# Will this change to a Trainium2 kernel pass its check?

The kernel runs 3 model parts in a row (ast, owsm, falcon3) on the 8 cores of one Trainium2 chip. It is written with Tile and Bass and kept as a source tree under src/, which a build step joins into one file. The check builds it, runs it in the instruction-level simulator with the race detector on, and compares the outputs with a reference. The source before the change passes.

## The change

~~~diff
--- a/src/ast/attend.py
+++ b/src/ast/attend.py
@@ -13,7 +13,7 @@
     for h in range(3):
         b, off, v0 = (0, Q * h, 0) if h < 2 else (1, 0, 64)
         for lo, n in Q_TILES:
-            tiles.append(Tile(a["qt"][:, b, off + lo:off + lo + n], a["kt"][:, b, :], lambda j, v0=v0: a["v"][:, j, v0:v0 + 128], n, h, lo))
+            tiles.append(Tile(a["qt"][:, b, off + lo:off + lo + n], a["kt"][:, b, :], lambda j, v0=v0: a["v"][:, j, v0:v0 + 128], n, h, lo, ready[b]))
     s.free.take(s.dve, of=["send"])
     done = []
     def finish(h, mixed, mark):
@@ -22,7 +22,6 @@
         out = sent(a)[rows, :, h // 2, :]
         done.append(s.dve.step(nc.vector.tensor_scalar(out, mixed[rows, 0:Q].rearrange("p (c t) -> p c t", c=8), project.bias(s, project.VA + h // 2, rows), None, ALU.add)))
         return done[-1]
-    s.pe.wait(*ready)
     Pipeline(s, tiles, finish).run({1: lambda: s.pe.wait(*project.values(s, relayed))})
     arrived, free = s.exchange.scatter(f"scatter_a{l}", got(a), sent(a), "R p s b t -> s p b (R t)", [done[-1]])
     s.free.give("send", free)
--- a/src/ast/config.py
+++ b/src/ast/config.py
@@ -4,5 +4,5 @@
 EXCHANGES = ["gather_a0", "scatter_a0", "gather_a1", "scatter_a1", "y0"]
 TURN_BANKS, OUT_BANKS, UP_BANKS, BIAS_BANK, WARM_BANK = (4, 5), (0, 1), (2, 3, 6, 7), 7, 6
 WARM_NORM, WARM_GATHER, WARM_SCATTER, WARM_FEED = 14, 20, 12, 8
-HOLDS = ["a0up5", "a1up5"]
+HOLDS = [("load", "a0oA"), ("load", "a0down1"), ("used", "a0up5"), ("used", "a1up5")]
 
--- a/src/ast/feed.py
+++ b/src/ast/feed.py
@@ -5,12 +5,13 @@
 from src.common.arena import T
 ACT = mybir.ActivationFunctionType
 TILES = 6
-def run(s, l, after):
+def run(s, l, after, meanwhile):
     nc, a = s.nc, s.a
     for i, b in enumerate(UP_BANKS):
         hidden.open_bank(s, b, f"a{l}b_up", 128 * TILES * i, TILES, s.rows.pick(f"a{l}b_up", T))
     warm.keep(s, TURN_BANKS[0], WARM_FEED)
     ready = norm.feed_forward(s, l, [after])
+    meanwhile()
     rhs, gelu = [a["hmine"][:, k, :] for k in range(KT)], []
     s.free.take(s.act, of=["hidt"])
     for i, b in enumerate(UP_BANKS):
--- a/src/ast/layer.py
+++ b/src/ast/layer.py
@@ -1,11 +1,15 @@
 from src.ast import attend, feed, norm, output, project
-def run(s, l, x, after, meanwhile):
+def run(s, l, x, after, others):
     got = norm.attention(s, l, x, after)
+    s.sp.wait(got)
+    others[0]()
     s.stream.release(got)
-    meanwhile()
     folded, biases = project.prepare(s, l)
     ready = project.keys_and_queries(s, l, got, folded, biases)
     arrived = attend.run(s, l, ready, project.relay(s, got))
+    if l == 0:
+        s.stream.release(arrived)
+    others[1]()
     out = output.run(s, l, arrived)
-    return feed.run(s, l, out)
+    return feed.run(s, l, out, others[2])
 
--- a/src/ast/project.py
+++ b/src/ast/project.py
@@ -8,7 +8,7 @@
 COLUMNS = {QA: ("q", 0), QB: ("q", 128), KA: ("k", 0), KB: ("k", 128), VA: ("v", 0), VB: ("v", 64)}
 PART = {"q": 0, "k": 192, "v": 384}
 def prepare(s, l):
-    w = s.stream.get(f"a{l}qkv", s.pe, s.pool)
+    w = s.stream.get(f"a{l}qkv", s.pe, s.dve)
     norm_bias = [s.cols[0].col16(f"a{l}b_a", k) for k in range(KT)]
     columns = [(f"a{l}b_{n}", lo, [w[:, k, PART[n] + lo:PART[n] + lo + 128] for k in range(KT)], norm_bias) for n, lo in COLUMNS.values()]
     _, biases = fold.bias_columns(s, BIAS_BANK, 0, columns, [s.rows.ready(), s.cols[0].ready])
@@ -20,7 +20,7 @@
     hall = a["hall"][:, :, 0:KT * T].rearrange("p c (k t) -> p c k t", k=KT)
     warm.keep(s, WARM_BANK, WARM_GATHER)
     pe.wait(folded, got)
-    half = bass.ds((s.pid % 2) * HALF, HALF)
+    half = bass.ds((s.core(pe) % 2) * HALF, HALF)
     def chain(bank, lo, rhs):
         s.free.take(pe, of=[bank])
         for k in range(KT):
@@ -35,15 +35,15 @@
         n = (128, 64)[block]
         s.act.wait(keys(kb, lo), biases)
         out = a["kt"][0:n, block, :].rearrange("p (i c) -> p i c", i=2)
-        marks.append(s.act.step(nc.scalar.activation(out, a.bank(kb[0], Q, 2)[0:n], ACT.Identity, bias=bias(s, c, slice(0, n)))))
+        copied = s.act.step(nc.scalar.activation(out, a.bank(kb[0], Q, 2)[0:n], ACT.Identity, bias=bias(s, c, slice(0, n))))
         for b in kb:
-            s.free.give(b, marks[-1])
+            s.free.give(b, copied)
         s.dve.wait(queries(qb, 128 * block), biases)
         for h in range(2 - block):
             rows = slice(64 * h, 64 * h + 64)
             out = a["qt"][rows, block, Q * h:Q * h + Q]
             done = s.dve.step(nc.vector.tensor_scalar(out, a.bank(qb, Q)[rows], bias(s, (QA, QB)[block], rows), 0.125, ALU.add, ALU.mult))
-        marks.append(done)
+        marks.append((copied, done))
         s.free.give(qb, done)
     s.stream.done(f"a{l}qkv", pe.last())
     return marks
--- a/src/common/attention.py
+++ b/src/common/attention.py
@@ -2,8 +2,8 @@
 ALU, ACT, AX = mybir.AluOpType, mybir.ActivationFunctionType, mybir.AxisListType
 SCORES, TURN, MIX = ((0, 1), (2, 3)), (4, 5), (6, 7)
 class Tile:
-    def __init__(self, q, k, v, nq, group, at, bias=None):
-        self.q, self.k, self.v, self.nq, self.group, self.at, self.bias = q, k, v, nq, group, at, bias
+    def __init__(self, q, k, v, nq, group, at, ready, bias=None):
+        self.q, self.k, self.v, self.nq, self.group, self.at, self.ready, self.bias = q, k, v, nq, group, at, ready, bias
 class Pipeline:
     def __init__(self, s, tiles, finish):
         self.s, self.nc, self.tiles, self.finish = s, s.nc, tiles, finish
@@ -16,6 +16,7 @@
         return self.s.a["prob"][0:self.tiles[t].nq, t % 3]
     def scores(self, t):
         s, nc, x = self.s, self.nc, self.tiles[t]
+        s.pe.wait(*x.ready)
         s.free.take(s.pe, of=SCORES[t % 2])
         out = s.a.bank(SCORES[t % 2][0], 320, 2)[0:x.nq]
         for i in range(2):
--- a/src/common/fold.py
+++ b/src/common/fold.py
@@ -15,9 +15,9 @@
     s.free.give(bank, done)
     return used, done
 def gains(s, out, w, columns, after):
-    g = s.pool
-    g.wait(*after)
+    v = s.dve
+    v.wait(*after)
     for k, c in enumerate(columns):
-        mark = g.step(s.nc.gpsimd.tensor_scalar(out[:, k], w[:, k], c, None, ALU.mult))
+        mark = v.step(s.nc.vector.tensor_scalar(out[:, k], w[:, k], c, None, ALU.mult))
     return mark
 
--- a/src/common/setup.py
+++ b/src/common/setup.py
@@ -15,16 +15,16 @@
         s.act.wait(s.dve.step(nc.vector.memset(a["stats"][:, c:c + 1], eps)))
     s.ident = consts.identity(s)
     s.pe.wait(consts.fill(s, s.dve, "zeros"), s.ident)
-    s.cols = [Columns(s, 0, ast_plan.columns(ins))]
-    s.rows = Rows(s, ast_plan.rows(ins, 0) + owsm_plan.rows(ins, 4), consts.fill(s, s.dve, "rows"))
+    s.cols = [Columns(s, s.act, 0, ast_plan.columns(ins))]
+    s.rows = Rows(s, ast_plan.rows(ins, 0) + owsm_plan.rows(ins, 4), consts.fill(s, s.pool, "rows"))
     return x.all()
 def rest(s):
     nc, a, ins = s.nc, s.a, s.ins
     s.act.step(nc.scalar.copy(a["x"][0:T, 0:768], a["y_bf"][0:T, 0:768]))
-    s.cols[0].turn(s.ident)
+    s.cols[0].turn(s.ident, 0)
     s.dve.wait(*[consts.fill(s, s.pool, n) for n in ("qt", "kt", "send")][-1:])
     s.act.wait(s.pool.last())
     s.flip = consts.flip(s)
-    s.cols += [Columns(s, 1, owsm_plan.columns(ins) + owsm_plan.taps(ins)), Columns(s, 2, owsm_plan.merge_taps(ins) + falcon_plan.columns(ins))]
+    s.cols += [Columns(s, s.sp, 1, owsm_plan.columns(ins) + owsm_plan.taps(ins)), Columns(s, s.sp, 2, owsm_plan.merge_taps(ins) + falcon_plan.columns(ins))]
     s.positions = owsm_plan.positions(s)
 
--- a/src/common/state.py
+++ b/src/common/state.py
@@ -7,8 +7,12 @@
         nc = tc.nc
         engines = {"pe": nc.tensor, "act": nc.scalar, "dve": nc.vector, "pool": nc.gpsimd, "sp": nc.sync}
         self.pe, self.act, self.dve, self.pool, self.sp = (Line(tc, e, n) for n, e in engines.items())
-        self.pid = nc.partition_id()
+        self.pid = {}
         self.rows = self.cols = self.stream = self.exchange = None
+    def core(self, line):
+        if line not in self.pid:
+            self.pid[line] = line.eng.partition_id()
+        return self.pid[line]
     def table(self, name):
         self.nc.scalar.preload_act_table_set(name + "_and_others")
 
--- a/src/common/stream.py
+++ b/src/common/stream.py
@@ -6,7 +6,7 @@
         self.name, self.shape, self.parts = name, shape, parts
         self.bytes = arena.size(shape, arena.BF)
 class Stream:
-    def __init__(self, tc, sp, pe, touch, pieces, first, holds):
+    def __init__(self, tc, sp, pe, touch, pieces, holds):
         self.nc, self.sp, self.pe, self.touch, self.pieces = tc.nc, sp, pe, touch, pieces
         self.lanes = [Loads(tc, f"lane{i}") for i in range(LANES)]
         self.index = {p.name: i for i, p in enumerate(pieces)}
@@ -18,10 +18,9 @@
             p.at, at = at, at + p.bytes
             p.need = max((j + 1 for j, q in live if q.at < p.at + p.bytes and p.at < q.at + q.bytes), default=0)
             live = [(j, q) for j, q in live if j >= p.need] + [(i, p)]
-        self.holds = [self.index[first]]
-        for name in holds:
-            used = self.index[name] + 1
-            self.holds.append(next(i for i, p in enumerate(pieces) if p.need > used))
+        for kind, name in holds:
+            i = self.index[name]
+            self.holds.append(i if kind == "load" else next(j for j, p in enumerate(pieces) if p.need > i + 1))
     def run(self):
         while self.next < len(self.pieces) and self.pieces[self.next].need <= len(self.used) and self.next not in self.holds[:1]:
             p, lane = self.pieces[self.next], self.lanes[self.next % LANES]
--- a/src/common/vectors.py
+++ b/src/common/vectors.py
@@ -21,26 +21,26 @@
         one = self.s.a["ident"][:, r:r + 1]
         return one if n == 1 else one.broadcast_to([P, n])
 class Columns:
-    def __init__(self, s, block, table):
+    def __init__(self, s, line, block, table):
         self.s, self.where, self.block, self.loads = s, {}, block, Loads(s.tc, f"cols{block}")
         self.rows = 0
         for names, src in table:
             k = src.shape[0]
             for i, name in enumerate(names):
                 self.where[name] = 128 * block + self.rows + i * (k // len(names))
-            self.loads.start(s.nc.scalar.dma_start(out=s.a["stage"][self.rows:self.rows + k, block, :], in_=src))
+            self.loads.start(line.eng.dma_start(out=s.a["stage"][self.rows:self.rows + k, block, :], in_=src))
             self.rows += k
         assert self.rows <= P
-    def turn(self, ident):
+    def turn(self, ident, bank):
         s, n = self.s, self.rows
-        out = s.a.bank_bf(self.block, P)[:, 0:n]
+        out = s.a.bank_bf(bank, P)[:, 0:n]
         s.pe.wait(ident, self.loads.all())
-        s.free.take(s.pe, of=[self.block])
+        s.free.take(s.pe, of=[bank])
         s.dve.wait(s.pe.step(s.nc.tensor.transpose(out, s.a["stage"][0:n, self.block, :], s.a["ident"][0:n, 0:n])))
         at = slice(128 * self.block, 128 * self.block + n)
         s.dve.step(s.nc.vector.tensor_copy(s.a["cols"][:, at], out))
         self.ready = s.dve.step(s.nc.vector.tensor_copy(s.a["cols16"][:, at], out))
-        s.free.give(self.block, self.ready)
+        s.free.give(bank, self.ready)
     def col(self, name, k):
         at = self.where[name] + k
         return self.s.a["cols"][:, at:at + 1]
--- a/src/falcon3/down.py
+++ b/src/falcon3/down.py
@@ -25,7 +25,7 @@
 def residual(s, y1, got):
     loads = Loads(s.tc, "fres")
     s.sp.wait(got)
-    loads.start(s.nc.sync.dma_start(out=s.a["fres"][0:N], in_=y1[FIRST:FIRST + N, bass.ds((s.pid % 4) * 256, 256)]))
+    loads.start(s.nc.sync.dma_start(out=s.a["fres"][0:N], in_=y1[FIRST:FIRST + N, bass.ds((s.core(s.sp) % 4) * 256, 256)]))
     return loads.all()
 def finish(s, got, res):
     nc, a, ps = s.nc, s.a, s.a.bank(SUM_BANK, 256)[0:N]
--- a/src/owsm/attend.py
+++ b/src/owsm/attend.py
@@ -11,12 +11,11 @@
     for h in range(2):
         for i in range(5):
             window = a["hankel"][:, h, 512 - 128 * i:1152 - 128 * i]
-            tiles.append(Tile(a["qt"][:, h, 128 * i:128 * i + 128], a["kt"][:, 0, :], lambda j: a["v"][:, j, 0:128], 128, 5 * h + i, 0, (a["flip"][:], window)))
+            tiles.append(Tile(a["qt"][:, h, 128 * i:128 * i + 128], a["kt"][:, 0, :], lambda j: a["v"][:, j, 0:128], 128, 5 * h + i, 0, ready, (a["flip"][:], window)))
     def finish(g, mixed, mark):
         rows, t = slice(64 * (g // 5), 64 * (g // 5) + 64), 1 + 128 * (g % 5)
         s.dve.wait(mark)
         return s.dve.step(nc.vector.tensor_scalar(a["mixn"][rows, t:t + 128], mixed[rows, 0:128], a["biases"][rows, project.V:project.V + 1], None, ALU.add))
-    s.pe.wait(*ready)
     Pipeline(s, tiles, finish).run({1: lambda: s.pe.wait(*project.values(s, relayed))} | hooks)
     m = a["mixn"][:]
     windows = bass.AP(tensor=m.tensor, offset=m.offset, ap=[list(m.ap[0]), [T, 8], [1, WIN]])
--- a/src/owsm/config.py
+++ b/src/owsm/config.py
@@ -6,5 +6,5 @@
 CONV_BANKS, LOC_BANKS, ATT_BANKS, MERGE_BANKS = (0, 1), (2, 3), (4, 5), ((6, 7), (0, 1))
 SUM_BANKS, UP_BANKS, WARM_BANK = (2, 3), (0, 1, 6, 7), 4
 WARM_NORM, WARM_MLP = 14, 8
-HOLDS = ["mup3"]
+HOLDS = [("used", "in3"), ("used", "mup3")]
 
--- a/src/owsm/edges.py
+++ b/src/owsm/edges.py
@@ -22,7 +22,7 @@
     nc, a, g = s.nc, s.a, s.pool
     g.wait(got)
     for near, side, u, t in ((0, 1, 0, 0), (2, 0, EDGE + T, WIN - 1)):
-        slot = a["edges"][:, bass.ds(s.pid + near, 1), side, :]
+        slot = a["edges"][:, bass.ds(s.core(g) + near, 1), side, :]
         e = slot[:, 0, 0:FLAG].rearrange("p (k e) -> p k e", k=8)
         g.step(nc.gpsimd.tensor_copy(a["uext"][:, :, u:u + EDGE], e[:, :, 0:EDGE]))
         g.step(nc.gpsimd.tensor_copy(a["aext"][:, :, t:t + 1], e[:, :, EDGE:EDGE + 1]))
--- a/src/owsm/layer.py
+++ b/src/owsm/layer.py
@@ -15,6 +15,7 @@
     s.dve.wait(clean)
     extended = []
     arrived = attend.run(s, [*ready, positions.all()], relayed, {6: lambda: extended.append(edges.extend(s, edges_got))})
+    s.stream.release(arrived)
     y0_home()
     loc = local.run(s, extended[0], taps)
     att = output.run(s, arrived)
--- a/src/owsm/plan.py
+++ b/src/owsm/plan.py
@@ -28,6 +28,6 @@
     loads = Loads(s.tc, "positions")
     for h in range(2):
         src = s.ins["owsm_pos_bias"][h:h + 1, :]
-        loads.start(s.nc.scalar.dma_start(out=s.a["hankel"][:, h, :], in_=bass.AP(tensor=src.tensor, offset=src.offset, ap=[[1, P], [1, 1152]])))
+        loads.start(s.nc.sync.dma_start(out=s.a["hankel"][:, h, :], in_=bass.AP(tensor=src.tensor, offset=src.offset, ap=[[1, P], [1, 1152]])))
     return loads
 
--- a/src/owsm/project.py
+++ b/src/owsm/project.py
@@ -5,15 +5,15 @@
 ALU, ACT = mybir.AluOpType, mybir.ActivationFunctionType
 Q, K, V = range(3)
 def prepare(s):
-    nc, g, w, out = s.nc, s.pool, s.stream.get("oqkv", s.pe, s.pool), s.a["wfold"]
+    nc, v, w, out = s.nc, s.dve, s.stream.get("oqkv", s.pe, s.dve), s.a["wfold"]
     norm_bias = [s.cols[1].col16("b_a", k) for k in range(KT)]
     _, biases = fold.bias_columns(s, BIAS_BANK, 0, [(f"b_{n}", 0, [w[:, i, k, :] for k in range(KT)], norm_bias) for i, n in enumerate("qkv")], [])
     by_tile = w[:].rearrange("p n k f -> p k n f")
     into = out[:, :, 0:384].rearrange("p k (n f) -> p k n f", n=3)
     mark = fold.gains(s, into, by_tile, [s.cols[1].col("g_a", k) for k in range(XT)], [])
     twins = s.a["hallk"][:, 0:KT - XT, 0:384].rearrange("p k (n f) -> p k n f", n=3)
-    g.wait(fold.gains(s, twins, by_tile[:, XT:KT], [s.cols[1].col("g_a", k) for k in range(XT, KT)], []))
-    mark = g.step(nc.gpsimd.tensor_tensor(into[:, 0:KT - XT], into[:, 0:KT - XT], twins, ALU.add))
+    v.wait(fold.gains(s, twins, by_tile[:, XT:KT], [s.cols[1].col("g_a", k) for k in range(XT, KT)], []))
+    mark = v.step(nc.vector.tensor_tensor(into[:, 0:KT - XT], into[:, 0:KT - XT], twins, ALU.add))
     return mark, biases
 def clear(s):
     g = s.pool
--- a/src/owsm/taps.py
+++ b/src/owsm/taps.py
@@ -4,8 +4,8 @@
 PLACES = [("taps", "tap", TAPS, k, j) for k in range(8) for j in range(TAPS)] + [("mtaps", "mtap", MERGE_TAPS, k, j) for k in range(16) for j in range(MERGE_TAPS)]
 def build(s, part, parts):
     n = len(PLACES)
-    s.pool.wait(s.cols[1].ready, s.cols[2].ready)
+    s.dve.wait(s.cols[1].ready, s.cols[2].ready)
     for tile, name, m, k, j in PLACES[n * part // parts:n * (part + 1) // parts]:
-        mark = s.pool.step(s.nc.gpsimd.tensor_scalar(s.a[tile][:, m * k + j, :], s.a["ident"][:], s.cols[1 if name == "tap" else 2].col(f"{name}{j}", k), None, ALU.mult))
+        mark = s.dve.step(s.nc.vector.tensor_scalar(s.a[tile][:, m * k + j, :], s.a["ident"][:], s.cols[1 if name == "tap" else 2].col(f"{name}{j}", k), None, ALU.mult))
     return mark
 
--- a/src/schedule.py
+++ b/src/schedule.py
@@ -29,16 +29,22 @@
     def done(self):
         return self.home, 1, [self.rows[:, :]]
 def layers(s, y0):
-    mark, x, clean = setup.begin(s), s.a["y_bf"][0:T, 0:768], None
+    mark, x = setup.begin(s), s.a["y_bf"][0:T, 0:768]
+    clean, made = [], []
+    def columns():
+        for i, c in enumerate(s.cols[1:]):
+            c.turn(s.ident, ast_config.TURN_BANKS[i])
+        clean.append(edges.clear(s))
+    def diagonals(l):
+        made.append(taps.build(s, l, ast_config.LAYERS))
+    def nothing():
+        pass
     for l in range(ast_config.LAYERS):
-        mark = ast_layer.run(s, l, x, [mark], (lambda: None) if l else (lambda: setup.rest(s)))
-        if l == 0:
-            for c in s.cols[1:]:
-                c.turn(s.ident)
-            clean = edges.clear(s)
-        made, x = taps.build(s, l, 2), s.a["x"][0:T, 0:768]
+        others = [nothing if l else lambda: setup.rest(s), nothing if l else columns, lambda: diagonals(l)]
+        mark = ast_layer.run(s, l, x, [mark], others)
+        x = s.a["x"][0:T, 0:768]
     last = mark
-    return owsm_layer.run(s, mark, made, clean, s.positions, lambda: y0.send(last), y0.arrive)
+    return owsm_layer.run(s, mark, made[-1], clean[0], s.positions, lambda: y0.send(last), y0.arrive)
 def run(tc, ins, outs):
     s = State(tc, ins, outs)
     nc, a = s.nc, s.a
@@ -48,14 +54,14 @@
     with nc.allow_low_precision("bf16 matmul operands"), tc.collective(replica_groups=CORES, shared_outs=shared, sems=2 * len(names)) as handle:
         s.exchange = Exchange(s, handle, names)
         pieces = ast_plan.pieces(ins) + owsm_plan.pieces(ins) + falcon_plan.pieces(ins)
-        s.stream = Stream(tc, s.sp, s.pe, a.touch, pieces, "a0up0", ast_config.HOLDS + owsm_config.HOLDS)
+        s.stream = Stream(tc, s.sp, s.pe, a.touch, pieces, ast_config.HOLDS + owsm_config.HOLDS)
         with section(s, "layers", [y0.done()]):
             mark = layers(s, y0)
         nc.sync.dma_start(out=outs[0][:, :], in_=y0.rows[:, :])
         with section(s, "falcon", [y1.done()]):
             got = falcon_norm.send(s, mark)
             s.stream.release(got)
-            y1.send(mark)
+            y1.send(got)
             res = down.residual(s, y1.rows, y1.got)
             hid = hidden.run(s, falcon_norm.gain(s, got))
             y1.arrive()
~~~

## Review

The diff moves owsm gains from the Pool line to the DVE line, changes Stream holds, and adds a stream release in src/owsm/layer.py. This read around that hunk asks: in what order are prepare, clear and the stream release issued in the owsm layer?

~~~text
$ cat -n src/owsm/layer.py | sed -n '1,40p'
1	from src.owsm import attend, edges, local, merge, mlp, norm, output, project, unit
2	def run(s, after, taps, clean, positions, y0_send, y0_home):
3	    got, hloc = norm.run(s, after)
4	    s.stream.release(got)
5	    x_ready = norm.residual(s, after)
6	    folded, biases = project.prepare(s)
7	    cleared = project.clear(s)
8	    unit_marks, gate = unit.project(s, hloc)
9	    centred = unit.centre(s, unit_marks)
10	    ready = project.keys_and_queries(s, got, folded, biases, cleared)
11	    relayed = project.relay(s, got)
12	    own = unit.turn(s, centred)
13	    edges_got = edges.gather(s, [*own, gate], clean)
14	    y0_send()
15	    s.dve.wait(clean)
16	    extended = []
17	    arrived = attend.run(s, [*ready, positions.all()], relayed, {6: lambda: extended.append(edges.extend(s, edges_got))})
18	    y0_home()
19	    loc = local.run(s, extended[0], taps)
20	    att = output.run(s, arrived)
21	    return mlp.run(s, merge.run(s, att, loc, x_ready))
~~~

Line 6 issues project.prepare, line 7 project.clear, and line 4 holds a release before them; line 17 runs attend. The diff moves prepare's gains and addition from Pool to DVE. This read of src/owsm/project.py asks: on which engine and with which waits does clear run, and which reader waits for folded, biases and cleared?

~~~text
$ cat -n src/owsm/project.py | sed -n '1,68p'
1	from concourse import mybir
2	from src.common import fold
3	from src.common.arena import C, T
4	from src.owsm.config import BIAS_BANK, KT, XT
5	ALU, ACT = mybir.AluOpType, mybir.ActivationFunctionType
6	Q, K, V = range(3)
7	def prepare(s):
8	    nc, g, w, out = s.nc, s.pool, s.stream.get("oqkv", s.pe, s.pool), s.a["wfold"]
9	    norm_bias = [s.cols[1].col16("b_a", k) for k in range(KT)]
10	    _, biases = fold.bias_columns(s, BIAS_BANK, 0, [(f"b_{n}", 0, [w[:, i, k, :] for k in range(KT)], norm_bias) for i, n in enumerate("qkv")], [])
11	    by_tile = w[:].rearrange("p n k f -> p k n f")
12	    into = out[:, :, 0:384].rearrange("p k (n f) -> p k n f", n=3)
13	    mark = fold.gains(s, into, by_tile, [s.cols[1].col("g_a", k) for k in range(XT)], [])
14	    twins = s.a["hallk"][:, 0:KT - XT, 0:384].rearrange("p k (n f) -> p k n f", n=3)
15	    g.wait(fold.gains(s, twins, by_tile[:, XT:KT], [s.cols[1].col("g_a", k) for k in range(XT, KT)], []))
16	    mark = g.step(nc.gpsimd.tensor_tensor(into[:, 0:KT - XT], into[:, 0:KT - XT], twins, ALU.add))
17	    return mark, biases
18	def clear(s):
19	    g = s.pool
20	    for h in range(2):
21	        g.wait(g.last())
22	        g.step(s.nc.gpsimd.memset(s.a["qt"][64 - 64 * h:128 - 64 * h, h, :], 0.0))
23	    g.wait(g.last())
24	    return g.last()
25	def keys_and_queries(s, got, folded, biases, cleared):
26	    nc, a, pe, w = s.nc, s.a, s.pe, s.a["wfold"]
27	    hall = a["hall"][:, :, 0:XT * T].rearrange("p c (k t) -> p c k t", k=XT)
28	    pe.wait(folded, got)
29	    done = {}
30	    for n, banks in ((K, (0, 1)), (Q, (2, 3))):
31	        for i, b in enumerate(banks):
32	            s.free.take(pe, of=[b])
33	            for k in range(XT):
34	                mm = nc.tensor.matmul(a.bank(b, 320), w[:, k, 128 * n:128 * n + 128], hall[:, 4 * i:4 * i + 4, k, :], start=k == 0, stop=k == XT - 1)
35	        done[n] = pe.step(mm)
36	    s.stream.done("oqkv", done[Q])
37	    s.act.wait(done[K], biases)
38	    out = a["kt"][:, 0, :].rearrange("p (i c) -> p i c", i=2)
39	    keys = s.act.step(nc.scalar.activation(out, a.bank(0, 320, 2), ACT.Identity, bias=a["biases"][:, K:K + 1]))
40	    s.dve.wait(done[Q], biases, cleared)
41	    for h in range(2):
42	        r = slice(64 * h, 64 * h + 64)
43	        out = a["qt"][r, h, :].rearrange("p (i c) -> p i c", i=2)
44	        queries = s.dve.step(nc.vector.tensor_scalar(out, a.bank(2, 320, 2)[r], a["biases"][r, Q:Q + 1], 0.125, ALU.add, ALU.mult))
45	    for b in range(4):
46	        s.free.give(b, keys if b < 2 else queries)
47	    return keys, queries
48	def relay(s, got):
49	    nc, a = s.nc, s.a
50	    s.pool.wait(got)
51	    for i in range(2):
52	        src = a["hall"][:, 4 * i:4 * i + 4, 0:XT * T].rearrange("p c (k t) -> p k c t", k=XT)
53	        mark = s.pool.step(nc.gpsimd.tensor_copy(a["hallk"][:].rearrange("p k (c t) -> p k c t", c=C)[:, :, 4 * i:4 * i + 4], src))
54	    return mark
55	def values(s, relayed):
56	    nc, a, pe, w = s.nc, s.a, s.pe, s.a["wfold"]
57	    pe.wait(relayed)
58	    marks = []
59	    for b, j0, n in ((6, 0, 4), (7, 4, 1)):
60	        s.free.take(pe, of=[b])
61	        for j in range(n):
62	            t = 128 * (j0 + j)
63	            for k in range(XT):
64	                mm = nc.tensor.matmul(a.bank(b, 512)[:, 128 * j:128 * j + 128], a["hallk"][:, k, t:t + 128], w[:, k, 256:384], start=k == 0, stop=k == XT - 1)
65	        s.act.wait(pe.step(mm))
66	        marks.append(s.act.step(nc.scalar.copy(a["v"][:, j0:j0 + n, 0:128], a.bank(b, 128 * n).rearrange("p (j f) -> p j f", j=n))))
67	        s.free.give(b, marks[-1])
68	    return marks
~~~

Clear stays on Pool, and relay at lines 48-53 writes hallk on Pool after got alone, while twins at line 14 is now written and read by DVE. First hazard: hallk overwrite; second: the qt memset in clear without the Pool gains ahead. This read of src/owsm/unit.py, called between them, asks: does Pool wait there on a later DVE step?

~~~text
$ cat -n src/owsm/unit.py | sed -n '1,70p'
1	from concourse import mybir
2	from src.common import hidden, norm
3	from src.common.arena import T
4	from src.owsm.config import EDGE, GATE_BANKS, KT, UNIT_BANKS, UNIT_TURN_BANKS
5	ALU, ACT = mybir.AluOpType, mybir.ActivationFunctionType
6	def project(s, hloc):
7	    nc, a = s.nc, s.a
8	    s.pe.wait(*hloc)
9	    unit, gate = [], []
10	    for i, b in enumerate(UNIT_BANKS):
11	        w = s.stream.get(f"in{2 + i}")
12	        s.free.take(s.pe, of=[b])
13	        nc.tensor.matmul(a.bank(b, 512)[0:T], s.rows.pick("b_in", T), s.rows.row("b_in", 1024 + 512 * i, 512), start=True, stop=False)
14	        for k in range(KT):
15	            mm = nc.tensor.matmul(a.bank(b, 512)[0:T], a["hloc"][:, k, :], w[:, k, :], start=False, stop=k == KT - 1)
16	        mark = s.pe.step(mm)
17	        s.stream.done(f"in{2 + i}", mark)
18	        s.act.wait(mark)
19	        unit.append(s.act.step(nc.scalar.activation(a["u32"][0:T, 512 * i:512 * i + 512], a.bank(b, 512)[0:T], ACT.Gelu_apprx_tanh)))
20	        s.free.give(b, unit[-1])
21	    for i, b in enumerate(GATE_BANKS):
22	        w = s.stream.get(f"in{i}")
23	        hidden.open_bank(s, b, "b_in", 512 * i, 4, s.rows.pick("b_in", T))
24	        mark = s.pe.step(hidden.add_tiles(s, b, 4, lambda k, m: w[:, k, 128 * m:128 * m + 128], [a["hloc"][:, k, :] for k in range(KT)]))
25	        s.stream.done(f"in{i}", mark)
26	        s.act.wait(mark)
27	        gate.append(s.act.step(nc.scalar.activation(a["aext"][:, 4 * i:4 * i + 4, 1:T + 1], a.bank(b, 320).rearrange("p (m t) -> p m t", m=4), ACT.Gelu_apprx_tanh)))
28	        s.free.give(b, gate[-1])
29	    s.table("natural_log_exp")
30	    return unit, gate[-1]
31	def centre(s, unit):
32	    u = s.a["u32"][0:T]
33	    root = norm.moments(s, [u[:, 0:512], u[:, 512:1024]], unit)
34	    return norm.centre(s, u, 1024, root)
35	def turn(s, marks):
36	    nc, a, done = s.nc, s.a, [None, None]
37	    for i, (ps, mark) in enumerate(norm.turn(s, UNIT_TURN_BANKS, KT, marks)):
38	        line = (s.dve, s.act)[i]
39	        line.wait(mark)
40	        for k in range(4):
41	            out, g, b = a["uext"][:, 4 * i + k, EDGE:EDGE + T], s.cols[1].col("g_s", 4 * i + k), s.cols[1].col("b_s", 4 * i + k)
42	            if i == 0:
43	                done[i] = s.dve.step(nc.vector.tensor_scalar(out, ps[:, k, :], g, b, ALU.mult, ALU.add))
44	            else:
45	                done[i] = s.act.step(nc.scalar.activation(out, ps[:, k, :], ACT.Identity, bias=b, scale=g))
46	        s.free.give(UNIT_TURN_BANKS[i], done[i])
47	    return done
~~~

unit.project names the PE and ACT lines and no Pool line, beside its calls to s.stream, and centre at lines 31-34 calls norm.moments and norm.centre, imported from src/common on line 2; whether Pool waits there is not shown. This read of src/common/norm.py asks: which engine runs moments and centre, and does any Pool wait follow a DVE step issued after the twins?

~~~text
$ cat -n src/common/norm.py | sed -n '1,70p'
1	from concourse import mybir
2	from src.common.arena import T
3	ALU, ACT = mybir.AluOpType, mybir.ActivationFunctionType
4	MEAN, VAR, ROOT, EPS, EPS6 = 60, 61, 62, 63, 59
5	def col(s, c, n=1):
6	    return s.a["stats"][0:T, c:c + n]
7	def inverse_root(s, at, eps, after):
8	    nc, act = s.nc, s.act
9	    act.wait(after)
10	    act.wait(act.step(nc.scalar.activation(col(s, at + 1), col(s, at), ACT.Ln, bias=col(s, eps))))
11	    return act.step(nc.scalar.activation(col(s, at + 1), col(s, at + 1), ACT.Exp, scale=-0.5))
12	def moments(s, chunks, after, double_first=False):
13	    nc, v, n = s.nc, s.dve, len(chunks)
14	    v.wait(*after)
15	    for i, c in enumerate(chunks):
16	        mark = v.step(nc.vector.bn_stats(col(s, 6 * i, 6), c))
17	    if double_first:
18	        v.wait(mark)
19	        mark, n = v.step(nc.vector.tensor_copy(col(s, 6 * n, 6), col(s, 0, 6))), n + 1
20	    v.wait(mark)
21	    mark = v.step(nc.vector.bn_aggr(col(s, MEAN, 2), col(s, 0, 6 * n)))
22	    return inverse_root(s, VAR, EPS, mark)
23	def centre(s, x, width, after, parts=2):
24	    nc, v, w = s.nc, s.dve, width // parts
25	    v.wait(after)
26	    s.free.take(v, of=["xhat"])
27	    return [v.step(nc.vector.tensor_scalar(s.a["xhat"][0:T, w * i:w * i + w], x[:, w * i:w * i + w], col(s, MEAN), col(s, ROOT), ALU.subtract, ALU.mult))
28	            for i in range(parts)]
29	def turn(s, banks, tiles, marks):
30	    nc, pe, out, n = s.nc, s.pe, [], tiles // len(banks)
31	    for i, b in enumerate(banks):
32	        pe.wait(marks[i * len(marks) // len(banks)] if len(marks) < len(banks) else marks[(i + 1) * len(marks) // len(banks) - 1])
33	        s.free.take(pe, of=[b])
34	        ps = s.a.bank_bf(b, n * T).rearrange("p (k t) -> p k t", k=n)
35	        for k in range(n):
36	            f = (n * i + k) * 128
37	            mark = pe.step(nc.tensor.transpose(ps[:, k, :], s.a["xhat"][0:T, f:f + 128], s.a["ident"][0:T, 0:T]))
38	        out.append((ps, mark))
39	    s.free.give("xhat", mark)
40	    return out
~~~

Moments and centre at lines 12-28 use DVE and ACT lines, so no Pool wait appeared there; the hallk hazard stays open. The diff also rewrites Stream holds, a third hazard: a piece got before its load, or a blocked queue. This read of src/common/stream.py asks: what do get, done and release wait on, and on which line?

~~~text
$ cat -n src/common/stream.py | sed -n '1,60p'
1	from src.common import arena
2	from src.common.order import Loads
3	LANES = 4
4	class Piece:
5	    def __init__(self, name, shape, parts):
6	        self.name, self.shape, self.parts = name, shape, parts
7	        self.bytes = arena.size(shape, arena.BF)
8	class Stream:
9	    def __init__(self, tc, sp, pe, touch, pieces, first, holds):
10	        self.nc, self.sp, self.pe, self.touch, self.pieces = tc.nc, sp, pe, touch, pieces
11	        self.lanes = [Loads(tc, f"lane{i}") for i in range(LANES)]
12	        self.index = {p.name: i for i, p in enumerate(pieces)}
13	        self.next, self.used, self.tile, self.landed, self.holds = 0, [], {}, {}, []
14	        at, live = arena.RING, []
15	        for i, p in enumerate(pieces):
16	            if at + p.bytes > arena.END:
17	                at = arena.RING
18	            p.at, at = at, at + p.bytes
19	            p.need = max((j + 1 for j, q in live if q.at < p.at + p.bytes and p.at < q.at + q.bytes), default=0)
20	            live = [(j, q) for j, q in live if j >= p.need] + [(i, p)]
21	        self.holds = [self.index[first]]
22	        for name in holds:
23	            used = self.index[name] + 1
24	            self.holds.append(next(i for i, p in enumerate(pieces) if p.need > used))
25	    def run(self):
26	        while self.next < len(self.pieces) and self.pieces[self.next].need <= len(self.used) and self.next not in self.holds[:1]:
27	            p, lane = self.pieces[self.next], self.lanes[self.next % LANES]
28	            self.sp.wait(lane.all(), *self.used[p.need - 1:p.need] if p.need else ())
29	            t = self.tile[p.name] = self.touch(self.nc.alloc_sbuf_tensor_at("w_" + p.name, p.shape, arena.BF, offset=p.at))
30	            for where, src in p.parts:
31	                lane.start(self.nc.sync.dma_start(out=t[where], in_=src))
32	            self.landed[p.name] = lane.all()
33	            self.next += 1
34	    def release(self, mark):
35	        self.holds.pop(0)
36	        self.sp.wait(mark)
37	        self.run()
38	    def get(self, name, *lines):
39	        for line in lines or (self.pe,):
40	            line.wait(self.landed[name])
41	        return self.touch(self.tile[name])
42	    def done(self, name, mark):
43	        self.used += [mark] * (self.index[name] + 1 - len(self.used))
44	        self.run()
~~~

get at lines 38-41 waits the piece's load on the given lines, release at 34-37 puts one wait on SP and resumes loads; nothing there names Pool. It imports src.common.order. This read of src/common/order.py asks: does Line.wait or Line.step order one engine against another without an explicit mark, and what does last return?

~~~text
$ cat -n src/common/order.py | sed -n '1,80p'
1	class Line:
2	    def __init__(self, tc, eng, name):
3	        self.eng, self.sem, self.n, self.seen = eng, tc.alloc_semaphore(name), 0, {}
4	    def step(self, inst):
5	        inst.then_inc(self.sem, 1)
6	        self.n += 1
7	        return self, self.n
8	    def last(self):
9	        return self, self.n
10	    def wait(self, *marks):
11	        for by, n in marks:
12	            if n > self.seen.get(by, 0):
13	                self.eng.wait_ge(by.sem, n)
14	                self.seen[by] = n
15	class Loads:
16	    def __init__(self, tc, name):
17	        self.sem, self.n = tc.alloc_semaphore(name), 0
18	    def start(self, dma):
19	        dma.then_inc(self.sem, 16)
20	        self.n += 16
21	    def all(self):
22	        return self, self.n
23	class Arrival:
24	    def __init__(self, handle):
25	        self.handle, self.sem, self.n = handle, handle.sem, 0
26	    def add(self, n):
27	        self.n += n
28	        return self, self.n
29	class Credits:
30	    def __init__(self):
31	        self.users = {}
32	    def take(self, *lines, of):
33	        for name in of:
34	            marks = self.users.pop(name, ())
35	            for line in lines:
36	                line.wait(*marks)
37	    def give(self, name, *marks):
38	        self.users[name] = [*self.users.get(name, ()), *marks]
~~~

Line.wait at lines 10-14 waits on explicit marks alone, and last at 8-9 returns the line's own count, so engines meet on named semaphores. prepare goes through fold.bias_columns before the gains. This read of src/common/fold.py asks: does bias_columns make Pool wait, and does gains hold any wait between lines?

~~~text
$ cat -n src/common/fold.py | sed -n '1,30p'
1	from concourse import mybir
2	ALU = mybir.AluOpType
3	def bias_columns(s, bank, at, columns, after):
4	    nc, pe, n = s.nc, s.pe, len(columns)
5	    pe.wait(*after)
6	    s.free.take(pe, of=[bank])
7	    ps = s.a.bank(bank, n)
8	    for i, (name, lo, tiles, norm_bias) in enumerate(columns):
9	        nc.tensor.matmul(ps[:, i:i + 1], s.rows.row(name, lo, 128), s.rows.pick(name, 1), start=True, stop=False)
10	        for k, w in enumerate(tiles):
11	            mm = nc.tensor.matmul(ps[:, i:i + 1], w, norm_bias[k], start=False, stop=k == len(tiles) - 1)
12	    used = pe.step(mm)
13	    s.dve.wait(used)
14	    done = s.dve.step(nc.vector.tensor_copy(s.a["biases"][:, at:at + n], ps))
15	    s.free.give(bank, done)
16	    return used, done
17	def gains(s, out, w, columns, after):
18	    g = s.pool
19	    g.wait(*after)
20	    for k, c in enumerate(columns):
21	        mark = g.step(s.nc.gpsimd.tensor_scalar(out[:, k], w[:, k], c, None, ALU.mult))
22	    return mark
~~~

bias_columns at lines 5-15 waits on PE and DVE, and gains waits once, on its own line; no Pool wait on DVE appeared. The hallk hazard needs the placement, KT and XT. This grep over src asks: where is hallk placed, who else touches it or the folded wfold, and what are KT and XT?

~~~text
$ grep -rnE 'hallk|wfold|\bXT\b|^.*KT.* = [0-9]|pool\.wait|g\.wait\(' src
src/schedule.py:27:        self.s.pool.wait(self.got)
src/common/arena.py:23:    ("hallk", [P, 6, C * T], BF), ("wfold", [P, 6, 576], BF), ("qt", [P, 2, 640], BF), ("kt", [P, 2, 640], BF),
src/common/arena.py:36:], ATTEND["hallk"][0])
src/common/consts.py:6:    g.wait(value)
src/common/fold.py:19:    g.wait(*after)
src/common/exchange.py:10:        self.s.pool.wait(*after)
src/common/exchange.py:18:        self.s.pool.wait(*[(e, e.n) for e in (*self.sent.values(), *self.got.values()) if e.n])
src/owsm/norm.py:4:from src.owsm.config import KT, TURN_BANKS, WARM_BANK, WARM_NORM, XT
src/owsm/norm.py:11:    halves = norm.turn(s, TURN_BANKS, XT, norm.centre(s, y, 128 * XT, root))
src/owsm/norm.py:19:    got, sent = s.exchange.gather("gather_o", a["hall"][:, :, 0:XT * T], a["xmine"][:, 0:XT * T], "R p f -> S p R f", copied)
src/owsm/norm.py:25:            if k % XT // 3 == half:
src/owsm/norm.py:37:    s.pool.wait(after)
src/owsm/config.py:1:D, KT, XT = 1024, 8, 6
src/owsm/edges.py:15:    g.wait(*ready, cleared)
src/owsm/edges.py:23:    g.wait(got)
src/owsm/edges.py:30:    g.wait(mark)
src/owsm/project.py:4:from src.owsm.config import BIAS_BANK, KT, XT
src/owsm/project.py:8:    nc, g, w, out = s.nc, s.pool, s.stream.get("oqkv", s.pe, s.pool), s.a["wfold"]
src/owsm/project.py:13:    mark = fold.gains(s, into, by_tile, [s.cols[1].col("g_a", k) for k in range(XT)], [])
src/owsm/project.py:14:    twins = s.a["hallk"][:, 0:KT - XT, 0:384].rearrange("p k (n f) -> p k n f", n=3)
src/owsm/project.py:15:    g.wait(fold.gains(s, twins, by_tile[:, XT:KT], [s.cols[1].col("g_a", k) for k in range(XT, KT)], []))
src/owsm/project.py:16:    mark = g.step(nc.gpsimd.tensor_tensor(into[:, 0:KT - XT], into[:, 0:KT - XT], twins, ALU.add))
src/owsm/project.py:21:        g.wait(g.last())
src/owsm/project.py:23:    g.wait(g.last())
src/owsm/project.py:26:    nc, a, pe, w = s.nc, s.a, s.pe, s.a["wfold"]
src/owsm/project.py:27:    hall = a["hall"][:, :, 0:XT * T].rearrange("p c (k t) -> p c k t", k=XT)
src/owsm/project.py:33:            for k in range(XT):
src/owsm/project.py:34:                mm = nc.tensor.matmul(a.bank(b, 320), w[:, k, 128 * n:128 * n + 128], hall[:, 4 * i:4 * i + 4, k, :], start=k == 0, stop=k == XT - 1)
src/owsm/project.py:50:    s.pool.wait(got)
src/owsm/project.py:52:        src = a["hall"][:, 4 * i:4 * i + 4, 0:XT * T].rearrange("p c (k t) -> p k c t", k=XT)
src/owsm/project.py:53:        mark = s.pool.step(nc.gpsimd.tensor_copy(a["hallk"][:].rearrange("p k (c t) -> p k c t", c=C)[:, :, 4 * i:4 * i + 4], src))
src/owsm/project.py:56:    nc, a, pe, w = s.nc, s.a, s.pe, s.a["wfold"]
src/owsm/project.py:63:            for k in range(XT):
src/owsm/project.py:64:                mm = nc.tensor.matmul(a.bank(b, 512)[:, 128 * j:128 * j + 128], a["hallk"][:, k, t:t + 128], w[:, k, 256:384], start=k == 0, stop=k == XT - 1)
src/owsm/taps.py:7:    s.pool.wait(s.cols[1].ready, s.cols[2].ready)
src/ast/config.py:1:LAYERS, D, KT, FF = 2, 768, 6, 3072
src/ast/project.py:15:    return fold.gains(s, s.a["wfold"], w, [s.cols[0].col(f"a{l}g_a", k) for k in range(KT)], [s.cols[0].ready]), biases
src/ast/project.py:19:    nc, a, pe, w = s.nc, s.a, s.pe, s.a["wfold"]
src/ast/project.py:52:    s.pool.wait(got)
src/ast/project.py:55:        mark = s.pool.step(nc.gpsimd.tensor_copy(a["hallk"][:].rearrange("p k (c t) -> p k c t", c=C)[:, :, 4 * i:4 * i + 4], src))
(48 lines in all)
~~~

The grep showed hallk as [P, 6, C*T] at arena.py:23, KT 8 and XT 6, so twins take k 0 to 1, columns 0 to 383, inside relay's region. It pointed to a Pool wait at src/owsm/norm.py:37 and the gather at line 19. This read asks: which marks stand behind got and that wait?

~~~text
$ cat -n src/owsm/norm.py | sed -n '8,46p'
8	    y = a["y_bf"][0:T]
9	    warm.keep(s, WARM_BANK, WARM_NORM)
10	    root = norm.moments(s, [y[:, 256 * i:256 * i + 256] for i in range(3)], [after], double_first=True)
11	    halves = norm.turn(s, TURN_BANKS, XT, norm.centre(s, y, 128 * XT, root))
12	    s.free.take(s.dve, s.act, of=["xmine"])
13	    copied = []
14	    for i, (ps, mark) in enumerate(halves):
15	        out = a["xmine"][:, 240 * i:240 * i + 240].rearrange("p (k t) -> p k t", t=T)
16	        line, copy = ((s.dve, nc.vector.tensor_copy), (s.act, nc.scalar.copy))[i]
17	        line.wait(mark)
18	        copied.append(line.step(copy(out, ps)))
19	    got, sent = s.exchange.gather("gather_o", a["hall"][:, :, 0:XT * T], a["xmine"][:, 0:XT * T], "R p f -> S p R f", copied)
20	    s.free.give("xmine", sent)
21	    marks = [None, None]
22	    for half, line in ((0, s.dve), (1, s.act)):
23	        line.wait(halves[half][1], copied[0], copied[1])
24	        for k in range(KT):
25	            if k % XT // 3 == half:
26	                src, g, b = halves[half][0][:, k % 3, :], s.cols[1].col("g_g", k), s.cols[1].col("b_g", k)
27	                if half == 0:
28	                    marks[0] = s.dve.step(nc.vector.tensor_scalar(a["hloc"][:, k, :], src, g, b, ALU.mult, ALU.add))
29	                else:
30	                    marks[1] = s.act.step(nc.scalar.activation(a["hloc"][:, k, :], src, ACT.Identity, bias=b, scale=g))
31	    s.table("gelu_apprx_tanh")
32	    for i, b in enumerate(TURN_BANKS):
33	        s.free.give(b, marks[i])
34	    return got, marks
35	def residual(s, after):
36	    nc, a = s.nc, s.a
37	    s.pool.wait(after)
38	    s.pool.step(nc.gpsimd.tensor_copy(a["x"][0:T, 0:768], a["y_bf"][0:T, 0:768]))
39	    return s.pool.step(nc.gpsimd.tensor_copy(a["x"][0:T, 768:1024], a["y_bf"][0:T, 0:256]))
~~~

got comes from the gather at line 19 with copied as its marks, both issued before prepare; residual at line 37 makes Pool wait for after, ahead of clear's qt memset. An earlier grep printed Pool waits at src/common/exchange.py:10 and 18. This read asks: which lines does an exchange block, SP or Pool?

~~~text
$ cat -n src/common/exchange.py | sed -n '1,45p'
1	from src.common.order import Arrival
2	CORES = [list(range(8))]
3	class Exchange:
4	    def __init__(self, s, handle, names):
5	        self.s, self.cc = s, handle
6	        self.got = {n: Arrival(handle.sems[2 * i]) for i, n in enumerate(names)}
7	        self.sent = {n: Arrival(handle.sems[2 * i + 1]) for i, n in enumerate(names)}
8	    def _send(self, name, out, in_, after, how):
9	        nc, got, sent = self.s.nc, self.got[name], self.sent[name]
10	        self.s.pool.wait(*after)
11	        inc = self.cc.remote_dma_broadcast_einops(out, in_, remote_sem=got.handle, local_sem=sent.handle, **how)
12	        return got.add(inc), sent.add(nc.gpsimd.remote_dma_broadcast_local_sem_inc)
13	    def gather(self, name, out, in_, pattern, after):
14	        return self._send(name, out, in_, after, {"repeat": pattern})
15	    def scatter(self, name, out, in_, pattern, after):
16	        return self._send(name, out, in_, after, {"rearrange": pattern})
17	    def settle(self):
18	        self.s.pool.wait(*[(e, e.n) for e in (*self.sent.values(), *self.got.values()) if e.n])
~~~

The sends at lines 8-12 wait on Pool for after and then issue a broadcast; SP is absent there, and no wait on a twins mark appears. The held-piece hazard in Stream remains open. This grep over src asks: in what order are pieces listed, and which get or release calls meet the load holds a0oA and a0down1?

~~~text
$ grep -rnE 'Piece\(|stream\.(get|release|done)|RING|END\b' src
src/schedule.py:57:            s.stream.release(got)
src/common/arena.py:3:BASE, END = 16512, 229344
src/common/arena.py:22:ATTEND, ATTEND_END = plan([
src/common/arena.py:26:OWSM, OWSM_END = plan([
src/common/arena.py:31:], ATTEND_END)
src/common/arena.py:33:FALCON, FALCON_END = plan([
src/common/arena.py:36:], ATTEND["hallk"][0])
src/common/arena.py:37:assert FALCON_END <= ATTEND_END
src/common/arena.py:38:RING = OWSM_END
src/common/arena.py:39:PLAN = FIXED | ATTEND | OWSM | SETUP | FALCON
src/common/arena.py:43:        self.slab = self.nc.alloc_sbuf_tensor("arena", [P, (END - self.nc.sbuf_base) // 2 - 64], BF)
src/common/stream.py:14:        at, live = arena.RING, []
src/common/stream.py:16:            if at + p.bytes > arena.END:
src/common/stream.py:17:                at = arena.RING
src/owsm/output.py:11:        w = s.stream.get(f"oo{i}")
src/owsm/output.py:13:        s.stream.done(f"oo{i}", mark)
src/owsm/layer.py:4:    s.stream.release(got)
src/owsm/mlp.py:35:        w = s.stream.get(f"mup{i}")
src/owsm/mlp.py:37:        s.stream.done(f"mup{i}", mark)
src/owsm/project.py:8:    nc, g, w, out = s.nc, s.pool, s.stream.get("oqkv", s.pe, s.pool), s.a["wfold"]
src/owsm/project.py:36:    s.stream.done("oqkv", done[Q])
src/owsm/unit.py:11:        w = s.stream.get(f"in{2 + i}")
src/owsm/unit.py:17:        s.stream.done(f"in{2 + i}", mark)
src/owsm/unit.py:22:        w = s.stream.get(f"in{i}")
src/owsm/unit.py:25:        s.stream.done(f"in{i}", mark)
src/owsm/merge.py:31:        w = s.stream.get(f"{weights}{k // 4}")
src/owsm/merge.py:35:            s.stream.done(f"{weights}{k // 4}", mark)
src/owsm/plan.py:9:    return [Piece(f"{name}{i}", [128, 8, 512], [(ALL, src[:, :, 512 * i:512 * i + 512])]) for i in order]
src/owsm/plan.py:12:    return [Piece(f"{name}{i}", [128, 4, 1024], [(ALL, src[:, i])]) for i in order]
src/owsm/plan.py:15:    return (by_columns(ins, "in", "in", (2, 3, 0, 1)) + [Piece("oqkv", [128, 3, 8, 128], qkv)] + by_columns(ins, "out", "out", range(2))
src/owsm/local.py:21:        w = s.stream.get(f"out{i}")
src/owsm/local.py:25:        s.stream.done(f"out{i}", mark)
src/ast/output.py:6:    wa, wb = s.stream.get(f"a{l}oA"), s.stream.get(f"a{l}oB")
src/ast/output.py:15:    s.stream.done(f"a{l}oB", mark)
src/ast/layer.py:4:    s.stream.release(got)
src/ast/feed.py:19:            return s.stream.get(f"a{l}up{m // 4}")[:, k, 128 * (m % 4):128 * (m % 4) + 128]
src/ast/feed.py:21:        s.stream.done(f"a{l}up{(TILES * i + TILES) // 4 - 1}", mark)
src/ast/feed.py:31:        mm = residual.add_products(s, OUT_BANKS, D // 2, a["hidt"][:, k, :], s.stream.get(f"a{l}down{k // 4}")[:, k % 4], last=k == 23)
src/ast/feed.py:34:            s.stream.done(f"a{l}down{k // 4}", mark)
src/ast/project.py:11:    w = s.stream.get(f"a{l}qkv", s.pe, s.pool)
(51 lines in all)
~~~

in2, in3, in0, in1, oqkv stand in that order at src/owsm/plan.py:15, and oo and out are got in output and local, which src/owsm/layer.py calls after the release. The AST order was not shown. The diff's config holds a0oA and a0down1, so this read of src/ast/plan.py asks: does a0qkv precede a0oA, and the up pieces precede a0down1?

~~~text
$ cat -n src/ast/plan.py | sed -n '1,40p'
1	from src.ast.config import D, FF, KT, LAYERS
2	from src.common.stream import Piece
3	ALL = slice(None)
4	def pieces(ins):
5	    out = []
6	    for l in range(LAYERS):
7	        parts = [((ALL, ALL, slice(192 * i, 192 * i + 192)), ins["ast_w_" + n][l].rearrange("(k p) n -> p k n", p=128)) for i, n in enumerate("qkv")]
8	        out.append(Piece(f"a{l}qkv", [128, KT, 576], parts))
9	        wo = ins["ast_w_o"][l].rearrange("(g r) n -> r g n", g=4)
10	        out.append(Piece(f"a{l}oA", [128, 4, D], [(ALL, wo[0:128])]))
11	        out.append(Piece(f"a{l}oB", [128, 4, D], [(slice(64, 128), wo[128:192])]))
12	        up = ins["ast_w_up"][l].rearrange("(k p) n -> p k n", p=128)
13	        out += [Piece(f"a{l}up{i}", [128, KT, 512], [(ALL, up[:, :, 512 * i:512 * i + 512])]) for i in range(6)]
14	        down = ins["ast_w_down"][l].rearrange("(i k p) n -> p i k n", p=128, k=4)
15	        out += [Piece(f"a{l}down{i}", [128, 4, D], [(ALL, down[:, i])]) for i in range(6)]
16	    return out
17	def rows(ins, r):
18	    def both(n):
19	        return [f"a{l}b_{n}" for l in range(LAYERS)], ins["ast_b_" + n][:, :]
20	    return [(r, [(*both("up"), FF)]), (r + 2, [(*both(n), k) for n, k in (("q", 192), ("k", 192), ("v", 192), ("o", D), ("down", D))])]
21	def columns(ins):
22	    return [([f"a{l}{n}" for l in range(LAYERS)], ins["ast_" + n][:, :].rearrange("l (k f) -> (l k) f", f=128)) for n in ("g_a", "b_a", "g_m", "b_m")]
~~~

src/ast/plan.py:8-15 lists qkv, oA, oB, up, down, so a0qkv precedes a0oA and every a0up piece precedes a0down1, and each load hold has its release ahead of the get. The ring offsets behind the used holds were not worked out. The hallk overwrite stays unguarded on the lines read; does the check report it?

## Verdict

1. The change moves fold.gains and the final addition of src/owsm/project.py:12-16 from Pool to DVE. They write and read twins, hallk k 0-1, columns 0-383 (line 14).
2. relay (lines 48-53) still overwrites hallk on Pool: columns 0-319, then 320-639 (4 cores of T = 80 each), over the six k. The bytes overlap.
3. Before, twins, addition and relay all ran on Pool, in order; clear's waits on g.last() (lines 21, 23) covered the addition too.
4. Now relay waits for got alone. got comes from the gather of src/owsm/norm.py:19, whose marks copied precede prepare. Pool's waits between are residual's after (norm.py:37) and clear's own last. unit.py and common/norm.py:12-40 use PE, ACT and DVE; order.py:10-14 orders by explicit marks alone. keys_and_queries makes PE wait for folded, not Pool. Relay can thus overwrite twins while DVE writes or reads them: this likely fires.
5. qt memset in clear: Pool waits for after at norm.py:37, issued ahead at src/owsm/layer.py:5, the mark of the last AST layer; likely closed.
6. Stream holds: six entries, six releases (three AST, two owsm, one falcon); ast/plan.py:8-15 puts the load holds after the pieces needed first. Ring offsets for the used holds were not computed: open, but weighed low, as is a cycle through the DVE taps.
7. The hallk race weighs most.

Forecast: data race.

## The check

~~~text
tile_stack_ast_owsm_falcon3.py: 43 modules, 1338 lines
E   concourse.bass_interp.WorkerRaceCondition: Worker process crashed during simulation: 1 (exit code 1), 3 (exit code 1), 5 (exit code 1), 7 (exit code 1), 8 (exit code 1)
E   Worker 1 raised bass_rust.RaceCondition: Single-core race (core 0)
E   WRITE(timed_kernel/hallk_113) without proper synchronization with prior op READ(timed_kernel/hallk_113) which is DVE instruction #249, but this WRITE is only synchronized with DVE instructions through #234.
E   Prior Instruction I-2082 : DVE TensorTensor wait:S[dve]>=248 out=[dt.bfloat16@timed_kernel/wfold_114_set:[[3456, 128], [576, 2], [1, 384]]] in=[dt.bfloat16@timed_kernel/wfold_114_set:[[3456, 128], [576, 2], [1, 384]], dt.bfloat16@timed_kernel/hallk_113_set:[[3840, 128], [640, 2], [1, 384]]] op=AluOpType.add  update:S[dve]++1 layer=timed_kernel
E   Current Instruction I-2248 :  PL TensorCopy wait:S[collective_10_88]>=16 out=[dt.bfloat16@timed_kernel/hallk_113_set:[[3840, 128], [640, 6], [1, 320]]] in=[dt.bfloat16@timed_kernel/hall_109_set:[[5120, 128], [80, 6], [640, 4], [1, 80]]]  update:S[pool]++1 layer=timed_kernel
E   Prior READ AP: PhysicalAccessPattern(ap=[[3840, 128], [640, 2], [1, 384]], offset=0, dtype=dt.bfloat16, dynamic_ap_info=None, memref='timed_kernel/hallk_113', memsetref='timed_kernel/hallk_113_set', shape_register=None, bass_ap=None)
E   Current WRITE AP: PhysicalAccessPattern(ap=[[3840, 128], [640, 6], [1, 320]], offset=0, dtype=dt.bfloat16, dynamic_ap_info=None, memref='timed_kernel/hallk_113', memsetref='timed_kernel/hallk_113_set', shape_register=None, bass_ap=None)
E   Shadow view of prior READ:1096
E   Shadow view of current WRITE:165
E   Prior Instruction Traceback:
E     File "test_sim_stack_ast_owsm_falcon3.py", line 1161, in test_tile_stack_ast_owsm_falcon3
E       _rtest()
E     File "test_sim_stack_ast_owsm_falcon3.py", line 867, in test_tile_stack_ast_owsm_falcon3
E       _ret = tile_stack_ast_owsm_falcon3_kernel(tc, ins, outs)
E     File "src/main.py:9, in tile_stack_ast_owsm_falcon3_kernel
E       schedule__run(tc, ins, outs)
E     File "src/schedule.py:59, in schedule__run
E       mark = schedule__layers(s, y0)
E     File "src/schedule.py:47, in schedule__layers
E       return owsm_layer__run(s, mark, made[-1], clean[0], s.positions, lambda: y0.send(last), y0.arrive)
E     File "src/owsm/layer.py:6, in owsm_layer__run
E       folded, biases = owsm_project__prepare(s)
E     File "src/owsm/project.py:16, in owsm_project__prepare
E       mark = v.step(nc.vector.tensor_tensor(into[:, 0:owsm_config__KT - owsm_config__XT], into[:, 0:owsm_config__KT - owsm_config__XT], twins, owsm_project__ALU.add))
E   Current Instruction Traceback:
E     File "test_sim_stack_ast_owsm_falcon3.py", line 1161, in test_tile_stack_ast_owsm_falcon3
E       _rtest()
E     File "test_sim_stack_ast_owsm_falcon3.py", line 867, in test_tile_stack_ast_owsm_falcon3
E       _ret = tile_stack_ast_owsm_falcon3_kernel(tc, ins, outs)
E     File "src/main.py:9, in tile_stack_ast_owsm_falcon3_kernel
E       schedule__run(tc, ins, outs)
E     File "src/schedule.py:59, in schedule__run
E       mark = schedule__layers(s, y0)
E     File "src/schedule.py:47, in schedule__layers
E       return owsm_layer__run(s, mark, made[-1], clean[0], s.positions, lambda: y0.send(last), y0.arrive)
E     File "src/owsm/layer.py:11, in owsm_layer__run
E       relayed = owsm_project__relay(s, got)
E     File "src/owsm/project.py:53, in owsm_project__relay
E       mark = s.pool.step(nc.gpsimd.tensor_copy(a["hallk"][:].rearrange("p k (c t) -> p k c t", c=common_arena__C)[:, :, 4 * i:4 * i + 4], src))
E   caused by RuntimeError: in instruction I-2248: OpDebugInfo(OpDebugInfoData { op_name: None, tensorizer_id: None, filename: Some("tile_stack_ast_owsm_falcon3.py"), lineno: Some(962), bass_funcname: Some("owsm_project__relay"), kernel_name: Some("test_tile_stack_ast_owsm_falcon3:timed_kernel"), 
E   (The other workers' errors are in this exception's `raised`, and on stderr.)
1 failed
~~~

## Finding the cause

The run reported the hallk race: relay's copy, I-2248, is synchronized with DVE only through #234, while the addition at src/owsm/project.py:16 is DVE instruction #249. Five workers raised. This grep of check.log asks: which tensors and instructions do the other workers name?

~~~text
$ grep -rnE 'without proper|Race\(|RaceCondition|Current Instruction I-|Prior Instruction I-' check.log
33:bass_rust.RaceCondition: Single-core race (core 0)
97:bass_rust.RaceCondition: Single-core race (core 6)
161:bass_rust.RaceCondition: Single-core race (core 7)
225:bass_rust.RaceCondition: Single-core race (core 2)
289:bass_rust.RaceCondition: Single-core race (core 4)
349:E   concourse.bass_interp.WorkerRaceCondition: Worker process crashed during simulation: 1 (exit code 1), 3 (exit code 1), 5 (exit code 1), 7 (exit code 1), 8 (exit code 1)
350:E   Worker 1 raised bass_rust.RaceCondition: Single-core race (core 0)
351:E   WRITE(timed_kernel/hallk_113) without proper synchronization with prior op READ(timed_kernel/hallk_113) which is DVE instruction #249, but this WRITE is only synchronized with DVE instructions through #234.
353:E   Prior Instruction I-2082 : DVE TensorTensor wait:S[dve]>=248 out=[dt.bfloat16@timed_kernel/wfold_114_set:[[3456, 128], [576, 2], [1, 384]]] in=[dt.bfloat16@timed_kernel/wfold_114_set:[[3456, 128], [576, 2], [1, 384]], dt.bfloat16@timed_kernel/hallk_113_set:[[3840, 128], [640, 2], [1, 384]]] op=AluOpType.add  up
354:E   Current Instruction I-2248 :  PL TensorCopy wait:S[collective_10_88]>=16 out=[dt.bfloat16@timed_kernel/hallk_113_set:[[3840, 128], [640, 6], [1, 320]]] in=[dt.bfloat16@timed_kernel/hall_109_set:[[5120, 128], [80, 6], [640, 4], [1, 80]]]  update:S[pool]++1 layer=timed_kernel
~~~

The log shows a single-core race on cores 0, 2, 4, 6 and 7; the grepped lines print the pair for core 0 alone, the DVE addition I-2082 and the Pool copy I-2248, with the race on hallk. The patch hands folded to relay. Does the check pass with Pool waiting for that mark before the copy?

The message names hallk: relay's first Pool copy (src/owsm/project.py:53, I-2248) writes k 0-5, columns 0-319, while the addition at line 16 (I-2082, DVE instruction #249) reads twins in k 0-1, columns 0-383. The copy waits for the gather's arrival, and Pool is ordered with DVE through #234 alone. Before the change the gains and the addition ran on Pool ahead of relay, and clear's Pool waits on g.last() (lines 21, 23) covered the addition. The change to lines 8, 15 and 16 of prepare, with gains moved to s.dve in src/common/fold.py, put them on DVE, and relay kept its single wait on got. The mark of the addition is folded, which src/owsm/layer.py gives to keys_and_queries for PE, but not to relay.

~~~diff
--- a/src/owsm/layer.py
+++ b/src/owsm/layer.py
@@ -8,7 +8,7 @@
     unit_marks, gate = unit.project(s, hloc)
     centred = unit.centre(s, unit_marks)
     ready = project.keys_and_queries(s, got, folded, biases, cleared)
-    relayed = project.relay(s, got)
+    relayed = project.relay(s, got, folded)
     own = unit.turn(s, centred)
     edges_got = edges.gather(s, [*own, gate], clean)
     y0_send()
--- a/src/owsm/project.py
+++ b/src/owsm/project.py
@@ -45,9 +45,9 @@
     for b in range(4):
         s.free.give(b, keys if b < 2 else queries)
     return keys, queries
-def relay(s, got):
+def relay(s, got, folded):
     nc, a = s.nc, s.a
-    s.pool.wait(got)
+    s.pool.wait(got, folded)
     for i in range(2):
         src = a["hall"][:, 4 * i:4 * i + 4, 0:XT * T].rearrange("p c (k t) -> p k c t", k=XT)
         mark = s.pool.step(nc.gpsimd.tensor_copy(a["hallk"][:].rearrange("p k (c t) -> p k c t", c=C)[:, :, 4 * i:4 * i + 4], src))
~~~

The hallk race should be gone: Pool waits for DVE #249 before both copies, and the addition follows the twins on DVE. The addition waits on no later Pool step in the lines read, so a cycle is unlikely. The check likely passes, though code after relay has not been run with the change.

~~~text
tile_stack_ast_owsm_falcon3.py: 43 modules, 1338 lines
Relative error of output 0 in the simulator: 3.905e-03
Relative error of output 1 in the simulator: 4.941e-03
Relative error of output 2 in the simulator: 5.732e-03
1 passed
~~~

The fix was run again with one part left out at a time (lines of the changed kernel):
- src/owsm/layer.py:11: needed; without it: E   TypeError: owsm_project__relay() missing 1 required positional argument: 'folded'
- src/owsm/project.py:48: needed; without it: E   TypeError: owsm_project__relay() takes 2 positional arguments but 3 were given
- src/owsm/project.py:50: needed; without it: E   concourse.bass_interp.WorkerRaceCondition: Worker process crashed during simulation: 2 (exit code 1), 4 (exit code 1), 6 (exit code 1)

## Why

The change moves the gains and the addition of prepare in src/owsm/project.py from Pool to DVE, while relay's copies stay on Pool. The addition reads twins in hallk (k 0-1, columns 0-383); relay's first copy overwrites columns 0-319 of all six k. Relay waited for got alone, the arrival of a gather issued before prepare. The first run raised RaceCondition on hallk: the copy was synchronized with DVE through #234, while the addition is #249. With folded, the addition's mark, added to relay's Pool wait, the check passed; leaving that wait out brought back a WorkerRaceCondition, its tensor not printed.

In these runs, relay's overwrite of hallk on Pool failed with the addition on DVE and no wait for it; it held with both on Pool and clear's waits on g.last() between, or with Pool waiting for folded.

Read before the verdict: src/owsm/layer.py:1-40, src/owsm/project.py:1-68, src/owsm/unit.py:1-70, src/common/norm.py:1-70, src/common/stream.py:1-60, src/common/order.py:1-80, src/common/fold.py:1-30, src/owsm/norm.py:8-46, src/common/exchange.py:1-45, src/ast/plan.py:1-40.
